# Will this change to a Trainium2 kernel pass its check?

The kernel runs 3 model parts in a row (glmedge, zamba, falcon3) on the 8 cores of one Trainium2 chip. It is written with Tile and Bass and kept as a source tree under src/, which a build step joins into one file. The check builds it, runs it in the instruction-level simulator with the race detector on, and compares the outputs with a reference. The source before the change passes.

## The change

~~~diff
--- a/src/common/vectors.py
+++ b/src/common/vectors.py
@@ -3,29 +3,29 @@
 PLAN = [
     ("rows", "const", 4864, [32, 128], BF16), ("vec", "const", 5120, [128, 32], F32), ("heads", "const", 5248, [128, 3, 8], BF16),
     ("gain", "const", 5312, [128, 16], BF16), ("gainf", "const", 5344, [128, 16], F32), ("wdt", "const", 5408, [128, 16, 8], BF16),
-    ("cosn", "const", 5664, [128, 3, 32], BF16), ("sinn", "const", 5856, [128, 3, 32], BF16), ("xown", "state", 12288, [128, 3, 256], BF16),
+    ("cosn", "const", 5664, [128, 3, 32], BF16), ("sinn", "const", 5856, [128, 3, 32], BF16),
 ]
 GM, ZA, GO, FA, COS, SIN, TAPS = 0, 2, 4, 8, 10, 11, 12
-SMALL = 16 * 12
+SMALL = 16 * 11
 def gain(k):
     k.sp.dma_start(out=k.t.gain[:], in_=k.ins["glmedge_g_a"].rearrange("(p k) -> p k", k=16)).then_inc(k.s.early, 16)
 def angles(k):
     for tile, name in ((k.t.cosn, "cos"), (k.t.sinn, "sin")):
         k.sp.dma_start(out=tile[:], in_=k.ins["glmedge_" + name].rearrange("(p b) i -> p b i", b=3)).then_inc(k.s.angles, 16)
+def taps(k):
+    pid, taps = k.act.partition_id(), k.ins["zamba_taps"]
+    rows = k.t.rows[TAPS:TAPS + 20, :]
+    k.act.dma_start(out=rows[0:16], in_=taps[:, bass.ds(pid * 512, 512)].rearrange("j (b c) -> b j c", b=4)).then_inc(k.s.small, 16)
+    pg = taps[:, 4096:4608].rearrange("j (i c) -> j i c", i=2)[:, :, bass.ds(pid // 2 * 64, 64)]
+    k.act.dma_start(out=rows[16:20].rearrange("j (i c) -> j i c", i=2), in_=pg).then_inc(k.s.small, 16)
 def load(k):
     t, ins = k.t, k.ins
     put = lambda out, source: k.sp.dma_start(out=out, in_=source).then_inc(k.s.small, 16)
-    put(t.xown[:], ins["glmedge_x"].rearrange("(b p) d -> p b d", p=128)[:, :, bass.ds(k.pid * 256, 256)])
     for row, n, name in ((GM, 2, "glmedge_g_m"), (ZA, 2, "zamba_g_a"), (GO, 4, "zamba_g_o"), (FA, 2, "falcon3_g_a")):
         put(t.rows[row:row + n, :], ins[name].rearrange("(m p) -> m p", p=128))
     yield
     put(t.rows[COS:COS + 1, :], ins["falcon3_cos"][:, :])
     put(t.rows[SIN:SIN + 1, :], ins["falcon3_sin"][:, :])
-    taps, pair = ins["zamba_taps"], k.pid // 2
-    put(t.rows[TAPS:TAPS + 16, :], taps[:, bass.ds(k.pid * 512, 512)].rearrange("j (b c) -> b j c", b=4))
-    pg = taps[:, 4096:4608].rearrange("j (i c) -> j i c", i=2)[:, :, bass.ds(pair * 64, 64)]
-    put(t.rows[TAPS + 16:TAPS + 20, :].rearrange("j (i c) -> j i c", i=2), pg)
-    yield
     for i, name in enumerate(("dt_bias", "a_log", "skip")):
         put(t.heads[:, i, :], ins["zamba_" + name][:].unsqueeze(0).to_broadcast([128, 8]))
     yield
--- a/src/glmedge/order.py
+++ b/src/glmedge/order.py
@@ -32,11 +32,13 @@
     qkv.project(k, 2, qkv.Q0)
     attention.mix(k, 0)
     prep.own(k)
-    attend(k, 1)
+    attention.scores(k, 1)
     qkv.project(k, 2, qkv.Q1)
+    attention.exponents(k, 1)
     qkv.values(k, 2)
+    attention.divide(k, 1)
+    qkv.rotate(k, 2)
     attention.transpose(k, 1)
-    qkv.rotate(k, 2)
     attention.mix(k, 1)
     attend(k, 2)
     oproj.project(k, 0)
--- a/src/glmedge/prep.py
+++ b/src/glmedge/prep.py
@@ -1,3 +1,4 @@
+import concourse.bass as bass
 from src.common import consts, norm, vectors
 from src.common.types import AF, BF16, OP
 from src.glmedge import config
@@ -57,7 +58,7 @@
     k.pe.wait_ge(s.small, vectors.SMALL)
     for m in range(2):
         for b in range(3):
-            k.pe.transpose(half[:, m * 384 + b * 128:m * 384 + (b + 1) * 128], t.xown[:, b, m * 128:(m + 1) * 128], t.ident[:])
+            k.pe.transpose(half[:, m * 384 + b * 128:m * 384 + (b + 1) * 128], t.x[:, b, bass.ds(k.own * 256 + m * 128, 128)], t.ident[:])
     vectors.turn(k, half[:, 768:800])
     k.act.wait_ge(s.vec_pe, 1)
     k.act.copy(t.vec[:], half[:, 768:800]).then_inc(s.own_act, 1)
--- a/src/schedule.py
+++ b/src/schedule.py
@@ -19,13 +19,16 @@
     prep.fetch(k, 1)
     stream.emit(k, [kv])
     prep.fetch(k, 2)
-    k.pid = k.sp.partition_id()
     stream.emit(k, [q])
     vectors.angles(k)
     small = vectors.load(k)
-    for load in (o, gate, up):
+    for load in (o, gate):
         stream.emit(k, [load])
         next(small)
+    stream.emit(k, [up])
+    vectors.taps(k)
+    k.own = k.pe.partition_id()
+    k.pid = k.sp.partition_id()
     for layer_loads in (zloads.pair, loads.late, vectors.steps, zloads.early, floads.keys, zloads.last, floads.loads, floads.last):
         stream.emit(k, layer_loads(k))
     k.act.preload_act_table_set(norm.TABLE)
~~~

## Review

The change moves the tap loads to the act queue, drops the xown tile and reorders attention steps. In src/glmedge/prep.py the transposes now read t.x in place of t.xown. What waits stand before those transposes, and which lines write or fetch t.x?

~~~text
$ cat -n src/glmedge/prep.py | sed -n '1,80p'
1	from src.common import consts, norm, vectors
2	from src.common.types import AF, BF16, OP
3	from src.glmedge import config
4	BANKS = (0, 1, 6, 7)
5	def fetch(k, b):
6	    sem = (k.s.x0, k.s.x1, k.s.x2)[b]
7	    k.sp.dma_start(out=k.t.x[:, b, :], in_=k.ins["glmedge_x"][b * 128:(b + 1) * 128, :]).then_inc(sem, 16)
8	def gain(k):
9	    t, s = k.t, k.s
10	    k.dve.wait_ge(s.early, 16)
11	    k.dve.tensor_copy(t.gainf[:], t.gain[:]).then_inc(s.tab_dve, 1)
12	def double(k):
13	    t, s = k.t, k.s
14	    k.dve.wait_ge(s.angles, 32)
15	    for to, of in ((t.cosd, t.cosn), (t.sind, t.sinn)):
16	        k.dve.tensor_copy(to[:, :, 0:64].rearrange("p b (i two) -> p b i two", two=2), of[:].unsqueeze(3).to_broadcast([128, 3, 32, 2])).then_inc(s.tab_dve, 1)
17	def transpose(k, b):
18	    t, s = k.t, k.s
19	    chunks = t.x[:, b, :].rearrange("p (q k) -> p q k", k=16)
20	    if b == 0:
21	        k.pe.wait_ge(s.const_dve, consts.IDENT)
22	        k.dve.wait_ge(s.tab_dve, 1)
23	    k.pe.wait_ge((s.x0, s.x1, s.x2)[b], 16)
24	    for g in range(4):
25	        n, half = 4 * b + g, k.bank[BANKS[g]][:].bitcast(BF16)
26	        if n >= 4:
27	            k.pe.wait_ge(s.prep_dve, n - 3)
28	        for i in range(4):
29	            last = k.pe.transpose(half[:, i * 128:(i + 1) * 128], chunks[:, :, 4 * g + i], t.ident[:])
30	        last.then_inc(s.prep_pe, 1)
31	        k.dve.wait_ge(s.prep_pe, n + 1)
32	        k.dve.tensor_tensor(out=t.xg[:, 4 * g:4 * g + 4, b * 128:(b + 1) * 128], in0=half[:, 0:512].rearrange("p (i t) -> p i t", i=4),
33	                            in1=t.gainf[:, 4 * g:4 * g + 4].unsqueeze(2).to_broadcast([128, 4, 128]), op=OP.mult).then_inc(s.prep_dve, 1)
34	def statistics(k, b):
35	    k.act.wait_ge((k.s.x0, k.s.x1, k.s.x2)[b], 16)
36	    k.act.wait_ge(k.s.stat_act, b)
37	    k.act.activation(k.t.junk[:], k.t.x[:, b, :], AF.Square, accum_out=k.t.ss[:, b:b + 1]).then_inc(k.s.stat_act, 1)
38	    k.act.wait_ge(k.s.stat_act, b + 1)
39	    k.act.wait_ge(k.s.const_dve, consts.IDENT)
40	    norm.root(k, slice(b, b + 1), config.FEATURES, config.EPS, 2 * b)
41	def scale_tables(k):
42	    k.dve.wait_ge(k.s.tab_act, 1)
43	    k.dve.wait_ge(k.s.bc_act, 3)
44	    rows = k.t.bc[:, 0:3, :].rearrange("p b t -> p (b t)").unsqueeze(1).to_broadcast([128, 2, 384])
45	    k.dve.tensor_tensor(out=k.t.tables[:], in0=k.t.tables[:], in1=rows, op=OP.mult).then_inc(k.s.tab_dve, 1)
46	def turn_tables(k):
47	    t, s, half = k.t, k.s, k.bank[4][:].bitcast(BF16)
48	    k.pe.wait_ge(s.tab_dve, 3)
49	    for i, of in enumerate((t.cosd, t.sind)):
50	        for b in range(3):
51	            last = k.pe.transpose(half[:, (3 * i + b) * 128:(3 * i + b + 1) * 128], of[:, b, :], t.ident[:])
52	    last.then_inc(s.tab_pe, 1)
53	    k.act.wait_ge(s.tab_pe, 1)
54	    k.act.copy(t.tables[:].rearrange("p i (q b) -> p i b q", b=3), half[:, 0:768].rearrange("p (i b q) -> p i b q", i=2, b=3)).then_inc(s.tab_act, 1)
55	def own(k):
56	    t, s, half = k.t, k.s, k.bank[5][:].bitcast(BF16)
57	    k.pe.wait_ge(s.small, vectors.SMALL)
58	    for m in range(2):
59	        for b in range(3):
60	            k.pe.transpose(half[:, m * 384 + b * 128:m * 384 + (b + 1) * 128], t.xown[:, b, m * 128:(m + 1) * 128], t.ident[:])
61	    vectors.turn(k, half[:, 768:800])
62	    k.act.wait_ge(s.vec_pe, 1)
63	    k.act.copy(t.vec[:], half[:, 768:800]).then_inc(s.own_act, 1)
64	    k.act.copy(t.xT[:], half[:, 0:768].rearrange("p (m t) -> p m t", m=2)).then_inc(s.own_act, 1)
65	    k.pool.wait_ge(s.own_act, 2)
66	    for m in range(2):
67	        k.pool.tensor_scalar(out=t.xTg[:, m, :], in0=t.xT[:, m, :], scalar1=t.vec[:, vectors.GM + m:vectors.GM + m + 1], scalar2=None, op0=OP.mult).then_inc(s.own_pool, 1)
~~~

Only the hunk in the change has been printed so far of src/glmedge/order.py, where attend(k, 1) is split into scores, exponents and divide. What does attend consist of, and what is the complete order of the steps around the change?

~~~text
$ cat -n src/glmedge/order.py | sed -n '1,70p'
1	from src.common import clock, norm
2	from src.glmedge import attention, down, ffn, oproj, prep, qkv
3	from src.zamba import prep as zprep
4	FRONT, REAR = (0, 1), (2, 3)
5	def emit(k):
6	    clock.keep(k, 24, 7)
7	    for b in range(2):
8	        prep.transpose(k, b)
9	        prep.statistics(k, b)
10	    qkv.project(k, 0, qkv.K)
11	    qkv.project(k, 0, qkv.V)
12	    prep.transpose(k, 2)
13	    prep.statistics(k, 2)
14	    qkv.project(k, 1, qkv.K)
15	    qkv.project(k, 1, qkv.V)
16	    qkv.project(k, 0, qkv.Q0)
17	    qkv.project(k, 0, qkv.Q1)
18	    prep.double(k)
19	    prep.turn_tables(k)
20	    norm.spread(k, 0, 5, 6, 3)
21	    prep.scale_tables(k)
22	    qkv.values(k, 0)
23	    qkv.project(k, 1, qkv.Q0)
24	    qkv.rotate(k, 0)
25	    qkv.project(k, 1, qkv.Q1)
26	    qkv.values(k, 1)
27	    qkv.project(k, 2, qkv.K)
28	    attend(k, 0)
29	    qkv.project(k, 2, qkv.V)
30	    qkv.rotate(k, 1)
31	    attention.transpose(k, 0)
32	    qkv.project(k, 2, qkv.Q0)
33	    attention.mix(k, 0)
34	    prep.own(k)
35	    attend(k, 1)
36	    qkv.project(k, 2, qkv.Q1)
37	    qkv.values(k, 2)
38	    attention.transpose(k, 1)
39	    qkv.rotate(k, 2)
40	    attention.mix(k, 1)
41	    attend(k, 2)
42	    oproj.project(k, 0)
43	    oproj.residual(k, 0)
44	    attention.transpose(k, 2)
45	    oproj.hand_over(k, 0)
46	    attention.mix(k, 2)
47	    for b in (1, 2):
48	        oproj.project(k, b)
49	        oproj.residual(k, b)
50	        oproj.hand_over(k, b)
51	    oproj.tell(k)
52	    feed(k, 0)
53	    feed(k, 1)
54	    feed(k, 2)
55	    feed(k, 3)
56	    feed(k, 4)
57	    down.project(k, 0, FRONT + REAR)
58	    feed(k, 5)
59	    zprep.emit(k)
60	    down.project(k, 1, FRONT + REAR)
61	    down.add(k, 0)
62	    down.project(k, 2, (0,))
63	    down.hand_over(k, 0)
64	    down.project(k, 2, (1, 2, 3))
65	    down.add(k, 1)
66	def attend(k, b):
67	    attention.scores(k, b)
68	    attention.exponents(k, b)
69	    attention.divide(k, b)
70	def feed(k, f):
~~~

The two excerpts showed that own waits on PE for s.small only and transpose waits PE for s.x0, s.x1 and s.x2, and that attend is scores, exponents and divide. What does the whole of src/common/vectors.py count on s.small, and where are its yields?

~~~text
$ cat -n src/common/vectors.py | sed -n '1,60p'
1	import concourse.bass as bass
2	from src.common.types import BF16, F32
3	PLAN = [
4	    ("rows", "const", 4864, [32, 128], BF16), ("vec", "const", 5120, [128, 32], F32), ("heads", "const", 5248, [128, 3, 8], BF16),
5	    ("gain", "const", 5312, [128, 16], BF16), ("gainf", "const", 5344, [128, 16], F32), ("wdt", "const", 5408, [128, 16, 8], BF16),
6	    ("cosn", "const", 5664, [128, 3, 32], BF16), ("sinn", "const", 5856, [128, 3, 32], BF16), ("xown", "state", 12288, [128, 3, 256], BF16),
7	]
8	GM, ZA, GO, FA, COS, SIN, TAPS = 0, 2, 4, 8, 10, 11, 12
9	SMALL = 16 * 12
10	def gain(k):
11	    k.sp.dma_start(out=k.t.gain[:], in_=k.ins["glmedge_g_a"].rearrange("(p k) -> p k", k=16)).then_inc(k.s.early, 16)
12	def angles(k):
13	    for tile, name in ((k.t.cosn, "cos"), (k.t.sinn, "sin")):
14	        k.sp.dma_start(out=tile[:], in_=k.ins["glmedge_" + name].rearrange("(p b) i -> p b i", b=3)).then_inc(k.s.angles, 16)
15	def load(k):
16	    t, ins = k.t, k.ins
17	    put = lambda out, source: k.sp.dma_start(out=out, in_=source).then_inc(k.s.small, 16)
18	    put(t.xown[:], ins["glmedge_x"].rearrange("(b p) d -> p b d", p=128)[:, :, bass.ds(k.pid * 256, 256)])
19	    for row, n, name in ((GM, 2, "glmedge_g_m"), (ZA, 2, "zamba_g_a"), (GO, 4, "zamba_g_o"), (FA, 2, "falcon3_g_a")):
20	        put(t.rows[row:row + n, :], ins[name].rearrange("(m p) -> m p", p=128))
21	    yield
22	    put(t.rows[COS:COS + 1, :], ins["falcon3_cos"][:, :])
23	    put(t.rows[SIN:SIN + 1, :], ins["falcon3_sin"][:, :])
24	    taps, pair = ins["zamba_taps"], k.pid // 2
25	    put(t.rows[TAPS:TAPS + 16, :], taps[:, bass.ds(k.pid * 512, 512)].rearrange("j (b c) -> b j c", b=4))
26	    pg = taps[:, 4096:4608].rearrange("j (i c) -> j i c", i=2)[:, :, bass.ds(pair * 64, 64)]
27	    put(t.rows[TAPS + 16:TAPS + 20, :].rearrange("j (i c) -> j i c", i=2), pg)
28	    yield
29	    for i, name in enumerate(("dt_bias", "a_log", "skip")):
30	        put(t.heads[:, i, :], ins["zamba_" + name][:].unsqueeze(0).to_broadcast([128, 8]))
31	    yield
32	def steps(k):
33	    k.sp.dma_start(out=k.t.wdt[:], in_=k.ins["zamba_w_dt"].rearrange("(k p) c -> p k c", p=128)).then_inc(k.s.steps, 16)
34	    return []
35	def turn(k, half):
36	    k.pe.wait_ge(k.s.small, SMALL)
37	    k.pe.transpose(half, k.t.rows[:], k.t.ident[0:32, 0:32]).then_inc(k.s.vec_pe, 1)
~~~

In src/glmedge/prep.py the x tile is filled on sp by fetch and read by transpose, statistics and now own. Which other lines in src/ place, read or write the x tile, the xown tile, or use k.pid and partition_id?

~~~text
$ grep -rnE 't\.x\b|"x"|xown|\.pid|partition_id|k\.own\b|self\.own|bass\.ds' src
src/schedule.py:22:    k.pid = k.sp.partition_id()
src/common/vectors.py:6:    ("cosn", "const", 5664, [128, 3, 32], BF16), ("sinn", "const", 5856, [128, 3, 32], BF16), ("xown", "state", 12288, [128, 3, 256], BF16),
src/common/vectors.py:18:    put(t.xown[:], ins["glmedge_x"].rearrange("(b p) d -> p b d", p=128)[:, :, bass.ds(k.pid * 256, 256)])
src/common/vectors.py:24:    taps, pair = ins["zamba_taps"], k.pid // 2
src/common/vectors.py:25:    put(t.rows[TAPS:TAPS + 16, :], taps[:, bass.ds(k.pid * 512, 512)].rearrange("j (b c) -> b j c", b=4))
src/common/vectors.py:26:    pg = taps[:, 4096:4608].rearrange("j (i c) -> j i c", i=2)[:, :, bass.ds(pair * 64, 64)]
src/build.py:67:        self.own = bound(n for n in self.tree.body if n not in self.drop)
src/build.py:71:        if name in self.own:
src/build.py:93:            if not local(n.id) and (n.id in self.own or n.id in self.names):
src/build.py:110:        if isinstance(n, (ast.FunctionDef, ast.AsyncFunctionDef, ast.ClassDef)) and not local(n.name) and n.name in self.own:
src/zamba/loads.py:11:    u, group = k.ins["zamba_w_u"].rearrange("(k p) c -> p k c", p=128), k.pid // 2
src/zamba/loads.py:13:    return [(plan.PG, (k.s.oproj_pe, 3), [(to[:, :, 64 * i:64 * i + 64], u[:, :, bass.ds(group * 64 + c, 64)]) for i, c in enumerate((4096, 4352))])]
src/zamba/loads.py:17:    return _halves(k, plan.V, u[:, :, bass.ds(k.pid * 512, 512)], ((s.qkv_pe, 3), (s.ffn_pe, 6))) + _halves(k, plan.Z, z, (None, None))
src/glmedge/plan.py:3:    ("x", "gather", 12384, [128, 3, 2048], BF16), ("xg", "gather", 24768, [128, 16, 384], BF16),
src/glmedge/prep.py:7:    k.sp.dma_start(out=k.t.x[:, b, :], in_=k.ins["glmedge_x"][b * 128:(b + 1) * 128, :]).then_inc(sem, 16)
src/glmedge/prep.py:19:    chunks = t.x[:, b, :].rearrange("p (q k) -> p q k", k=16)
src/glmedge/prep.py:37:    k.act.activation(k.t.junk[:], k.t.x[:, b, :], AF.Square, accum_out=k.t.ss[:, b:b + 1]).then_inc(k.s.stat_act, 1)
src/glmedge/prep.py:60:            k.pe.transpose(half[:, m * 384 + b * 128:m * 384 + (b + 1) * 128], t.xown[:, b, m * 128:(m + 1) * 128], t.ident[:])
~~~

The order file showed that attend(k, 1) is followed by the Q1 projection, values, transpose, rotate and mix, which the change interleaves differently. Which banks and semaphores do scores, exponents, divide, transpose and mix use in src/glmedge/attention.py?

~~~text
$ cat -n src/glmedge/attention.py | sed -n '1,80p'
1	from src.common import consts, exchange, softmax
2	from src.common.types import BF16
3	from src.glmedge import config
4	def scores(k, b):
5	    t, s, n = k.t, k.s, (b + 1) * 128
6	    if b == 0:
7	        k.pe.wait_ge(s.const_pool, consts.MASKS)
8	        k.pe.wait_ge(s.prep_dve, 12)
9	    k.pe.wait_ge(s.qkv_dve, 3 * b + 3)
10	    for h in range(2):
11	        ps, u = k.bank[6 + h], 2 * b + h
12	        if b > 0:
13	            k.pe.wait_ge(s.att_act, u - 1)
14	        k.pe.matmul(ps[:, :n], t.rot[:, 1 + h, b * 128:(b + 1) * 128], t.rot[:, 0, :n], start=True, stop=False)
15	        k.pe.matmul(ps[:, n - 128:n], t.ident[:], t.mask[:], start=False, stop=True).then_inc(s.att_pe, 1)
16	def exponents(k, b):
17	    t, s, n, two = k.t, k.s, (b + 1) * 128, slice(2 * b, 2 * b + 2)
18	    k.dve.wait_ge(s.att_pe, 2 * b + 2)
19	    softmax.shift(k, k.psum[:, 6:8, 0:n], [t.stat[:, i, two] for i in range(4)], config.SCALE, s.att_max, 2 * b)
20	    k.act.wait_ge(s.att_max, 2 * b + 2)
21	    for u in (2 * b, 2 * b + 1):
22	        softmax.exponent(k, t.p[:, u, :n], k.bank[6 + u % 2][:, :n], t.stat[:, 1, u:u + 1], t.stat[:, 2, u:u + 1], config.SCALE).then_inc(s.att_act, 1)
23	def divide(k, b):
24	    t, s, n, two = k.t, k.s, (b + 1) * 128, slice(2 * b, 2 * b + 2)
25	    k.dve.wait_ge(s.att_act, 2 * b + 2)
26	    rows = [(t.p[:, u, :n], t.stat[:, 3, u:u + 1]) for u in (2 * b, 2 * b + 1)]
27	    softmax.divide(k, rows, [t.stat[:, i, two] for i in range(4)], s.att_dve, 3 * b)
28	def transpose(k, b):
29	    t, s, half = k.t, k.s, k.bank[0][:].bitcast(BF16)
30	    k.pe.wait_ge(s.prep_dve, 12)
31	    k.pe.wait_ge(s.att_pt, b)
32	    for h in range(2):
33	        k.pe.wait_ge(s.att_dve, 3 * b + h + 2)
34	        for r in range(b + 1):
35	            last = k.pe.transpose(half[:, h * 384 + r * 128:h * 384 + (r + 1) * 128], t.p[:, 2 * b + h, r * 128:(r + 1) * 128], t.ident[:])
36	    last.then_inc(s.att_tp, 1)
37	    k.act.wait_ge(s.att_tp, b + 1)
38	    k.act.copy(t.pT[:, :, 0:b + 1, b * 128:(b + 1) * 128], half[:, 0:768].rearrange("p (h r t) -> p h r t", h=2, r=3)[:, :, 0:b + 1, :]).then_inc(s.att_pt, 1)
39	def mix(k, b):
40	    t, s, ps = k.t, k.s, k.bank[1]
41	    k.pe.wait_ge(s.v_act, b + 1)
42	    k.pe.wait_ge(s.att_mix, b)
43	    k.pe.wait_ge(s.att_pt, b + 1)
44	    for h in range(2):
45	        for r in range(b + 1):
46	            last = k.pe.matmul(ps[:, h * 128:(h + 1) * 128], t.v[:, r, :], t.pT[:, h, r, b * 128:(b + 1) * 128], start=r == 0, stop=r == b)
47	    last.then_inc(s.att_pv, 1)
48	    k.act.wait_ge(s.att_pv, b + 1)
49	    k.act.copy(t.m_mix[:, b, :], ps[:, 0:256]).then_inc(s.att_mix, 1)
50	    k.pool.wait_ge(s.att_mix, b + 1)
51	    if b == 0:
52	        k.pool.wait_ge(s.entered, 16)
53	    exchange.send(k, exchange.MIX, b, t.m_mix[:, b, :], s.sent)
~~~

The order file also calls qkv.project, qkv.values and qkv.rotate between the split attention steps. Which banks, counters and engines do these use in src/glmedge/qkv.py?

~~~text
$ cat -n src/glmedge/qkv.py | sed -n '1,80p'
1	from src.common import consts, matmul, stream
2	from src.common.types import AF, OP
3	from src.glmedge import plan
4	K, Q0, Q1, V = range(4)
5	def project(k, b, i):
6	    t, s, ps = k.t, k.s, k.bank[2 + b % 2]
7	    kv, q = stream.view(k, plan.WKV, 2, 16, 128), stream.view(k, plan.WQ, 16, 256)
8	    x, out = t.xg[:, :, b * 128:(b + 1) * 128], ps[:, i * 128:(i + 1) * 128]
9	    if i == K:
10	        if b == 0:
11	            k.pe.wait_ge(s.full[plan.WKV], 32)
12	        elif b == 2:
13	            k.pe.wait_ge(s.v_act, 1)
14	        k.pe.wait_ge(s.prep_dve, 4 * b + 4)
15	    elif (i, b) == (Q0, 0):
16	        k.pe.wait_ge(s.full[plan.WQ], 32)
17	    if i == V:
18	        matmul.run(k, out, [(x[:, c, :], kv[:, 1, c, :]) for c in range(16)])
19	        return
20	    w = kv[:, 0] if i == K else q[:, :, i * 128 - 128:i * 128]
21	    last = matmul.run(k, out, [(w[:, c, :], x[:, c, :]) for c in range(16)])
22	    if i < Q1:
23	        return
24	    last.then_inc(s.qkv_pe, 1)
25	    k.act.wait_ge(s.qkv_pe, b + 1)
26	    if b == 2:
27	        k.act.wait_ge(s.qkv_dve, 3)
28	    k.act.copy(t.raw[:, b % 2], ps[:, 0:384].rearrange("p (i t) -> p i t", i=3)).then_inc(s.qkv_act, 1)
29	def rotate(k, b):
30	    t, s, ps = k.t, k.s, k.bank[4]
31	    three, cols = [128, 3, 128], slice(b * 128, (b + 1) * 128)
32	    table = lambda i: t.tables[:, i, cols].unsqueeze(1).to_broadcast(three)
33	    k.pe.wait_ge(s.const_dve, consts.PERM)
34	    k.pe.wait_ge(s.tab_act, 1)
35	    k.pe.wait_ge(s.qkv_act, b + 1)
36	    k.pe.wait_ge(s.qkv_dve, 3 * b)
37	    k.pe.matmul(ps[:, 0:384], t.perm[:], t.raw[:, b % 2].rearrange("p i t -> p (i t)"), start=True, stop=True).then_inc(s.perm_pe, 1)
38	    k.dve.wait_ge(s.qkv_act, b + 1)
39	    k.dve.wait_ge(s.tab_dve, 4)
40	    k.dve.wait_ge(s.qkv_dve, 3 * b)
41	    k.dve.tensor_tensor(out=t.ra[:], in0=t.raw[:, b % 2], in1=table(0), op=OP.mult).then_inc(s.qkv_dve, 1)
42	    k.dve.wait_ge(s.perm_pe, b + 1)
43	    k.dve.tensor_tensor(out=t.rb[:], in0=ps[:, 0:384].rearrange("p (i t) -> p i t", i=3), in1=table(1), op=OP.mult).then_inc(s.qkv_dve, 1)
44	    k.dve.wait_ge(s.qkv_dve, 3 * b + 2)
45	    k.dve.tensor_tensor(out=t.rot[:, :, cols], in0=t.ra[:], in1=t.rb[:], op=OP.add).then_inc(s.qkv_dve, 1)
46	def values(k, b):
47	    k.act.wait_ge(k.s.norm_act, 2 * b + 2)
48	    k.act.activation(k.t.v[:, b, :], k.bank[2 + b % 2][:, 384:512], AF.Copy, scale=k.t.rs[:, b:b + 1]).then_inc(k.s.v_act, 1)
~~~

Those lines showed xown in the state region at 12288 and x in the gather region at 12384, SMALL counting 12 transfers with two yields before the heads loads, and raw, v and bank indices of the reordered steps. Which other tiles are placed in the gather, state and const regions, at which offsets?

~~~text
$ grep -rnE '"(gather|state|const|ffn|stream|work|attn)[a-z]*", *[0-9]+' src
src/common/norm.py:4:    ("ss", "state", 13824, [128, 12], F32), ("rs", "state", 13888, [128, 12], F32), ("eight", "state", 13952, [128, 8], F32),
src/common/norm.py:5:    ("bc", "state", 9216, [128, 6, 128], F32),
src/common/outputs.py:3:PLAN = [("nat", "state", 12288, [128, 3, 256], BF16)]
src/common/consts.py:3:    ("ident", "const", 0, [128, 128], BF16), ("identf", "const", 256, [128, 128], F32), ("tri", "const", 768, [128, 128], F32),
src/common/consts.py:4:    ("onesf", "const", 1280, [128, 128], F32), ("ones", "const", 1792, [128, 128], BF16), ("mask", "const", 2048, [128, 128], BF16),
src/common/consts.py:5:    ("maskT", "const", 2304, [128, 128], BF16), ("perm", "const", 2560, [128, 128], BF16), ("pick", "const", 2816, [128, 8, 128], BF16),
src/common/consts.py:6:    ("eps6", "const", 6112, [128, 1], F32), ("eps5", "const", 6144, [128, 1], F32),
src/common/vectors.py:4:    ("rows", "const", 4864, [32, 128], BF16), ("vec", "const", 5120, [128, 32], F32), ("heads", "const", 5248, [128, 3, 8], BF16),
src/common/vectors.py:5:    ("gain", "const", 5312, [128, 16], BF16), ("gainf", "const", 5344, [128, 16], F32), ("wdt", "const", 5408, [128, 16, 8], BF16),
src/common/vectors.py:6:    ("cosn", "const", 5664, [128, 3, 32], BF16), ("sinn", "const", 5856, [128, 3, 32], BF16), ("xown", "state", 12288, [128, 3, 256], BF16),
src/common/exchange.py:10:    ("g_mix", "gather", 0, [128, 3, 8, 256], BF16), ("g_x2", "gather", 0, [128, 3, 8, 258], BF16),
src/common/exchange.py:11:    ("g_x1", "gather", 12384, [128, 3, 8, 258], BF16), ("g_part", "gather", 24768, [128, 3, 8, 258], BF16),
src/zamba/plan.py:4:    ("zs", "gather", 20576, [128, 2, 512], BF16),
src/zamba/plan.py:9:    ("ga", "state", 0, [128, 512], BF16), ("gg", "state", 1024, [128, 512], BF16), ("gq", "state", 2048, [128, 4, 128], BF16),
src/zamba/plan.py:10:    ("zy", "state", 3072, [128, 2, 128], F32), ("nrun", "state", 4096, [128, 384], BF16), ("th", "state", 4864, [128, 512], BF16),
src/zamba/plan.py:11:    ("dx", "state", 5888, [128, 3, 8], F32), ("dl", "state", 5984, [128, 3, 8], F32), ("dt", "state", 6080, [128, 3, 8], F32),
src/zamba/plan.py:12:    ("dh", "state", 6176, [128, 3, 8], F32), ("da", "state", 6272, [128, 3, 8], F32), ("dr", "state", 6368, [128, 3, 8], F32),
src/zamba/plan.py:13:    ("split", "state", 6464, [128, 2, 3, 24], BF16), ("ea", "state", 6752, [128, 8], F32), ("skip", "state", 6784, [128, 4], BF16),
src/zamba/plan.py:14:    ("go", "state", 6816, [128, 4], BF16), ("run", "state", 6848, [128, 384], BF16),
src/glmedge/plan.py:3:    ("x", "gather", 12384, [128, 3, 2048], BF16), ("xg", "gather", 24768, [128, 16, 384], BF16),
src/glmedge/plan.py:4:    ("xT", "state", 0, [128, 2, 384], BF16), ("xTg", "state", 1536, [128, 2, 384], F32), ("x1", "state", 4608, [128, 2, 384], F32),
src/glmedge/plan.py:5:    ("x2", "state", 7680, [128, 2, 384], BF16), ("hid", "message", 12928, [128, 6, 384], BF16),
~~~

The plan showed x at gather 12384 and exchange.py line 11 puts g_x1 at gather 12384 too, so x and g_x1 share bytes. Which send, credit and wait does src/common/exchange.py use to guard g_x1 against early arrival?

~~~text
$ cat -n src/common/exchange.py | sed -n '1,75p'
1	from src.common.types import BF16, F32, GROUPS, I32
2	MIX, X1, PART, X2, ZPART = range(5)
3	KIND = ("mix", "x1", "part", "x2", "zpart")
4	TO_EACH = (False, False, True, False, True)
5	WIDTH = (256, 258, 258, 258, 258)
6	BYTES = 3 * 3 * 8 * 258 * 2
7	SPARE = 12384
8	CREDITS = 2
9	PLAN = [
10	    ("g_mix", "gather", 0, [128, 3, 8, 256], BF16), ("g_x2", "gather", 0, [128, 3, 8, 258], BF16),
11	    ("g_x1", "gather", 12384, [128, 3, 8, 258], BF16), ("g_part", "gather", 24768, [128, 3, 8, 258], BF16),
12	    ("m_mix", "message", 0, [128, 3, 256], BF16), ("m_x1", "message", 1536, [128, 3, 258], BF16),
13	    ("m_x2", "message", 3104, [128, 3, 258], BF16), ("m_part", "message", 4672, [128, 2, 8, 258], BF16),
14	]
15	def place(k, kind, b):
16	    return (k.t.g_mix, k.t.g_x1, k.t.g_part, k.t.g_x2, k.t.g_part)[kind][:, b]
17	def sums(k, kind, b):
18	    return place(k, kind, b)[:, :, 256:258].bitcast(F32).rearrange("p r o -> p (r o)")
19	def enter(k):
20	    k.pool.remote_sem_update_broadcast(k.s.entered, k.s.told, bir_kernel_barrier=GROUPS)
21	def to_all(k, out, message, here, sent):
22	    k.pool.remote_dma_broadcast_einops(out.bitcast(I32), message.bitcast(I32), remote_sem=here, local_sem=sent, repeat="R p c -> S p R c")
23	def to_columns(k, out, message, here, sent):
24	    k.pool.remote_dma_broadcast_einops(out.bitcast(I32), message.bitcast(I32), remote_sem=here, local_sem=sent, repeat="R p c -> S p (R c)")
25	def to_each(k, out, message, here, sent):
26	    k.pool.remote_dma_broadcast_einops(out.bitcast(I32), message.bitcast(I32), remote_sem=here, local_sem=sent, rearrange="R p S c -> S p R c")
27	def send(k, kind, b, message, sent):
28	    out, here = place(k, kind, b)[:, :, 0:message.shape[-1]], k.s.recv[kind][b]
29	    if TO_EACH[kind]:
30	        to_each(k, out, message, here, sent)
31	    else:
32	        to_all(k, out, message, here, sent)
33	def tell(k, c, kind):
34	    k.pool.remote_sem_update_broadcast(k.s.credit[c], k.s.told, release=[place(k, kind, b) for b in range(3)])
~~~

The order file sends x1 through oproj.hand_over after project and residual, while own now reads x after mix(k, 0). Which waits stand before the x1 sending in src/glmedge/oproj.py?

~~~text
$ cat -n src/glmedge/oproj.py | sed -n '1,70p'
1	from src.common import exchange, matmul, norm, stream, vectors
2	from src.common.types import AF, OP
3	from src.glmedge import plan
4	def bank(k, b):
5	    return k.bank[3 - b % 2]
6	def _squares(k, b):
7	    return k.t.sq[:, b % 2]
8	def project(k, b):
9	    s, w = k.s, stream.view(k, plan.WO, 16, 256)
10	    if b == 0:
11	        k.pe.wait_ge(s.full[plan.WO], 32)
12	    k.pe.wait_ge(s.v_act, (2, 3, 3)[b])
13	    if b == 2:
14	        k.pe.wait_ge(s.oproj_dve, 3)
15	    k.pe.wait_ge(s.recv[exchange.MIX][b], 16)
16	    heads = exchange.place(k, exchange.MIX, b)
17	    for m in range(2):
18	        pairs = [(w[:, c, m * 128:(m + 1) * 128], heads[:, c // 2, c % 2 * 128:c % 2 * 128 + 128]) for c in range(16)]
19	        last = matmul.run(k, bank(k, b)[:, m * 128:(m + 1) * 128], pairs)
20	    last.then_inc(s.oproj_pe, 1)
21	def residual(k, b):
22	    t, s, cols, ps = k.t, k.s, slice(b * 128, (b + 1) * 128), bank(k, b)
23	    k.dve.wait_ge(s.own_pool, 2)
24	    k.dve.wait_ge(s.oproj_pe, b + 1)
25	    k.dve.tensor_tensor(out=t.x1[:, :, cols], in0=ps[:, 0:256].rearrange("p (m t) -> p m t", m=2), in1=t.xT[:, :, cols], op=OP.add).then_inc(s.oproj_dve, 1)
26	    for m in range(2):
27	        k.dve.scalar_tensor_tensor(out=t.m_x1[:, b, m * 128:(m + 1) * 128], in0=ps[:, m * 128:(m + 1) * 128], scalar=t.vec[:, vectors.GM + m:vectors.GM + m + 1],
28	                                   in1=t.xTg[:, m, cols], op0=OP.mult, op1=OP.add).then_inc(s.oproj_dve, 1)
29	    k.act.wait_ge(s.oproj_dve, 3 * b + 1)
30	    if b == 2:
31	        k.act.wait_ge(s.ss_pe, 1)
32	    k.act.activation(_squares(k, b), t.x1[:, :, cols], AF.Square).then_inc(s.oproj_act, 1)
33	def hand_over(k, b):
34	    s, ps = k.s, k.bank[5][:, 448 + b:449 + b]
35	    if b == 0:
36	        k.pe.wait_ge(s.own_act, 2)
37	    k.pe.wait_ge(s.oproj_act, b + 1)
38	    norm.partial(k, _squares(k, b), ps)
39	    norm.attach(k, b + 1, ps, k.t.m_x1[:, b, 256:])
40	    k.pool.wait_ge(s.ss_dve, b + 1)
41	    exchange.send(k, exchange.X1, b, k.t.m_x1[:, b, :], s.sent)
42	def tell(k):
43	    k.pool.wait_ge(k.s.oproj_pe, 3)
44	    exchange.tell(k, 0, exchange.MIX)
~~~

The exponents and divide steps call src/common/softmax.py with att_max and att_dve bases. Which increments and self-waits does each helper make, so that the split order can be checked?

~~~text
$ cat -n src/common/softmax.py | sed -n '1,40p'
1	from src.common.types import AF, AX, OP
2	def shift(k, scores, stat, scale, sem, before):
3	    k.dve.tensor_reduce(out=stat[0], in_=scores, axis=AX.X, op=OP.max).then_inc(sem, 1)
4	    k.dve.wait_ge(sem, before + 1)
5	    k.dve.tensor_scalar(out=stat[1], in0=stat[0], scalar1=-scale, scalar2=None, op0=OP.mult).then_inc(sem, 1)
6	def exponent(k, weights, scores, shift, total, scale):
7	    return k.act.activation(weights, scores, AF.Exp, bias=shift, scale=scale, accum_out=total)
8	def divide(k, rows, stat, sem, before):
9	    k.dve.reciprocal(stat[3], stat[2]).then_inc(sem, 1)
10	    k.dve.wait_ge(sem, before + 1)
11	    for weights, inverse in rows:
12	        k.dve.tensor_scalar(out=weights, in0=weights, scalar1=inverse, scalar2=None, op0=OP.mult).then_inc(sem, 1)
~~~

Exchange line 11 and plan line 3 overlap g_x1 with x, send has no receiver wait, and the path to hand_over(0) waits recv MIX 0 but nothing from a peer's own; the softmax counts stay in order. Hand_over in oproj.py line 33 goes through norm.partial and norm.attach before the X1 send, which were not yet opened. Do these helpers in src/common/norm.py wait for anything that a peer sends after its own?

~~~text
$ cat -n src/common/norm.py | sed -n '1,60p'
1	from src.common.types import AF, F32
2	TABLE = "natural_log_exp_and_others"
3	PLAN = [
4	    ("ss", "state", 13824, [128, 12], F32), ("rs", "state", 13888, [128, 12], F32), ("eight", "state", 13952, [128, 8], F32),
5	    ("bc", "state", 9216, [128, 6, 128], F32),
6	]
7	def eps_tile(k, eps):
8	    return {1e-6: k.t.eps6, 1e-5: k.t.eps5}[eps]
9	def gathered(k, n, parts, width, eps):
10	    k.act.wait_ge(k.s.norm_act, 3 * n - 3)
11	    k.act.activation(k.t.eight[:], parts, AF.Copy, accum_out=k.t.ss[:, n:n + 1]).then_inc(k.s.norm_act, 1)
12	    root(k, slice(n, n + 1), width, eps, 3 * n - 2)
13	def root(k, cols, width, eps, before):
14	    t, s = k.t, k.s
15	    k.act.wait_ge(s.norm_act, before)
16	    k.act.activation(t.rs[:, cols], t.ss[:, cols], AF.Ln, bias=eps_tile(k, eps)[:], scale=1.0 / width).then_inc(s.norm_act, 1)
17	    k.act.wait_ge(s.norm_act, before + 1)
18	    k.act.activation(t.rs[:, cols], t.rs[:, cols], AF.Exp, scale=-0.5).then_inc(s.norm_act, 1)
19	def spread(k, n, bank, ready, count=1, first=0):
20	    t, s, ps = k.t, k.s, k.bank[bank][:, first:first + 128 * count]
21	    k.pe.wait_ge(s.norm_act, ready)
22	    k.pe.wait_ge(s.bc_act, n)
23	    for i in range(count):
24	        last = k.pe.matmul(ps[:, i * 128:(i + 1) * 128], t.rs[:, n + i:n + i + 1].to_broadcast([128, 128]), t.identf[:], start=True, stop=True)
25	    last.then_inc(s.norm_pe, count)
26	    k.act.wait_ge(s.norm_pe, n + count)
27	    k.act.copy(t.bc[:, n % 6:n % 6 + count, :], ps.rearrange("p (i t) -> p i t", i=count)).then_inc(s.bc_act, count)
28	def partial(k, squares, out, last=True):
29	    blocks = squares.shape[1]
30	    for m in range(blocks):
31	        ins = k.pe.matmul(out, squares[:, m, :], k.t.ones[:, 0:1], start=m == 0, stop=m == blocks - 1)
32	    if last:
33	        ins.then_inc(k.s.ss_pe, 1)
34	def attach(k, count, ps, message):
35	    k.dve.wait_ge(k.s.ss_pe, count)
36	    k.dve.tensor_copy(message.bitcast(F32), ps).then_inc(k.s.ss_dve, 1)
~~~

In norm.py partial has no wait and attach waits only on the local counter ss_pe; they increment ss_pe and ss_dve. Is the read of x in own, left unordered against a peer's X1 block 0, what the check reports?

## Verdict

1. The change drops xown, so own on PE reads t.x; it moves two tap loads to the act queue and interleaves attention and qkv steps.
2. Count: SMALL falls to 11 transfers: 4 rows, cos, sin, 2 taps, 3 heads. Two next(small) calls reach the heads yield. The PE waits in own and turn want the full total.
3. Reordering: DVE order stays shift, divide, rotate; rotate(2) waits qkv_act 3, and the Q1 copy precedes exponents on act. Bank 4 is guarded by qkv_dve 6. No cycle seen.
4. Memory: x lies at gather 12384, as does g_x1. Block 0 of g_x1 covers 8*258*2 = 4128 bytes, all of x block 0 (4096 bytes) and 32 bytes of block 1.
5. Before, the PE transposes and act statistics read x ahead of the MIX 0 send; own read xown in the state region.
6. Now own follows mix(k, 0). A peer's X1 block 0 needs recv MIX 0 (oproj line 15); send takes no credit. MIX 0 leaves after att_mix 1, not after own.
7. Core p reads bytes 512p to 512p+512 of block 0, while slot p-1 ends at 516p, so a peer's slot overlaps there for p of 1 or more. Blocks 1 and 2 need MIX 1, after own on PE.
8. The PE register offset stays open. Step 6 weighs most: data race.

Forecast: data race.

## The check

~~~text
tile_stack_glmedge_zamba_falcon3.py: 46 modules, 1614 lines
E   concourse.bass_interp.WorkerRaceCondition: Worker process crashed during simulation: 1 (exit code 1), 4 (exit code 1), 5 (exit code 1), 7 (exit code 1), 8 (exit code 1)
E   Worker 1 raised bass_rust.RaceCondition: Multi-core race on timed_kernel/g_x1_119: prior op issued by core 0, current op issued by core 7 (detected on core 0)
E   WRITE(timed_kernel/g_x1_119) without proper synchronization with prior op READ(timed_kernel/x_128) which is core 0 PE instruction #269, but this WRITE is only synchronized with core 0 PE instructions through #267.
E   Prior Instruction I-754 :  PE Matmult out=[dt.bfloat16@psum_set+5248:[[8192, 128], [1, 128]]] in=[dt.bfloat16@timed_kernel/ident_94_set:[[128, 128], [1, 128]], dt.bfloat16@timed_kernel/x_128_set:R[PE_tmp_4461][[6144, 128], [1, 128]]] start_tensor_calc=True stop_tensor_calc=True is_transpose=True tile_size=(128, 128) tile_position=(0, 0)  layer=timed_kernel
E   Current Instruction I-921 :  PL RemoteDMABroadcastHostgenTriggerAnt wait:S[ss_dve]>=1 out=[dt.int32@timed_kernel/g_x1_119_set:[[3096, 128], [1, 1032]]] in=[dt.int32@timed_kernel/m_x1_122_set:[[387, 128], [1, 129]]] contiguous_bytes=516 remote_sem=216 remote_sem_name=recv_x10 local_sem_update=SyncUpdate(sync_type='semaphore', id=194, ant_name='sent', update_mode='sem-add-imm', update_value=16, update_reg=None) src_stride_d=0 src_stride_i=262144 src_stride_j=0 dst_stride_s=516 dst_stride_i=262144 dst_stride_j=0 dim_i=128 dim_j=1 dst_shared=False cce=0 cce_dtype=0 replica_group_size=8 port_peer_only=False  layer=timed_kernel
E   Prior READ AP: PhysicalAccessPattern(ap=[[6144, 128], [1, 128]], offset=2048, dtype=dt.bfloat16, dynamic_ap_info=None, memref='timed_kernel/x_128', memsetref='timed_kernel/x_128_set', shape_register=None, bass_ap=None)
E   Current WRITE AP: PhysicalAccessPattern(ap=[[3096, 128], [1, 129]], offset=903, dtype=dt.int32, dynamic_ap_info=None, memref='timed_kernel/g_x1_119', memsetref='timed_kernel/g_x1_119_set', shape_register=None, bass_ap=None)
E   Shadow view of prior READ:334
E   Shadow view of current WRITE:518
E   Prior Instruction Traceback:
E     File "test_sim_stack_glmedge_zamba_falcon3.py", line 1161, in test_tile_stack_glmedge_zamba_falcon3
E       _rtest()
E     File "test_sim_stack_glmedge_zamba_falcon3.py", line 867, in test_tile_stack_glmedge_zamba_falcon3
E       _ret = tile_stack_glmedge_zamba_falcon3_kernel(tc, ins, outs)
E     File "src/main.py:16, in tile_stack_glmedge_zamba_falcon3_kernel
E       schedule__run(tc, ins, outs)
E     File "src/schedule.py:150, in schedule__run
E       glmedge_order__emit(k)
E     File "src/glmedge/order.py:34, in glmedge_order__emit
E       glmedge_prep__own(k)
E     File "src/glmedge/prep.py:61, in glmedge_prep__own
E       k.pe.transpose(half[:, m * 384 + b * 128:m * 384 + (b + 1) * 128], t.x[:, b, glmedge_prep__bass.ds(k.own * 256 + m * 128, 128)], t.ident[:])
E   Current Instruction Traceback:
E     File "test_sim_stack_glmedge_zamba_falcon3.py", line 1161, in test_tile_stack_glmedge_zamba_falcon3
E       _rtest()
E     File "test_sim_stack_glmedge_zamba_falcon3.py", line 867, in test_tile_stack_glmedge_zamba_falcon3
E       _ret = tile_stack_glmedge_zamba_falcon3_kernel(tc, ins, outs)
E     File "src/main.py:16, in tile_stack_glmedge_zamba_falcon3_kernel
E       schedule__run(tc, ins, outs)
E     File "src/schedule.py:150, in schedule__run
E       glmedge_order__emit(k)
E     File "src/glmedge/order.py:47, in glmedge_order__emit
E       glmedge_oproj__hand_over(k, 0)
E     File "src/glmedge/oproj.py:41, in glmedge_oproj__hand_over
E       common_exchange__send(k, common_exchange__X1, b, k.t.m_x1[:, b, :], s.sent)
E     File "src/common/exchange.py:32, in common_exchange__send
E       common_exchange__to_all(k, out, message, here, sent)
E     File "src/common/exchange.py:22, in common_exchange__to_all
E       k.pool.remote_dma_broadcast_einops(out.bitcast(common_types__I32), message.bitcast(common_types__I32), remote_sem=here, local_sem=sent, repeat="R p c -> S p R c")
E     File "concourse/bass.py", line 830, in remote_dma_broadcast_einops
E   (The other workers' errors are in this exception's `raised`, and on stderr.)
1 failed
~~~

## Finding the cause

The check reported a data race: core 7's X1 block 0 write to g_x1 against core 0's PE read of x in own. The cause is the position of own after mix(k, 0). Does placing own ahead of mix(k, 0) order the read before the MIX 0 message and clear the check?

The message names a WRITE to g_x1 by core 7, sent at oproj.py line 41, against core 0's PE READ of x in own. The read starts at element 2048 (byte 4096, block 1); slot 7 of g_x1 starts at 903*4 = 3612 and holds 516 bytes, so it ends at 4128. Both tiles start at gather 12384. Core 7 can send X1 block 0 once recv MIX 0 is full (oproj.py line 15). Core 0's MIX 0 follows its own mix(k, 0) on PE, through att_pv and att_mix, but order.py calls prep.own after mix(k, 0), so the send covers PE only up to mix. The replacement of xown by x in the transposes of own set it off.

~~~diff
--- a/src/glmedge/order.py
+++ b/src/glmedge/order.py
@@ -30,8 +30,8 @@
     qkv.rotate(k, 1)
     attention.transpose(k, 0)
     qkv.project(k, 2, qkv.Q0)
+    prep.own(k)
     attention.mix(k, 0)
-    prep.own(k)
     attention.scores(k, 1)
     qkv.project(k, 2, qkv.Q1)
     attention.exponents(k, 1)
~~~

The kernel likely passes. Own's six PE reads of x then precede the mix matmul whose att_pv increment leads to MIX 0, so a peer's X1 block 0 follows them. Bank 5 is likely still safe, since scores(0) already waits for qkv_dve 3, which follows bc_act 3 on DVE.

~~~text
tile_stack_glmedge_zamba_falcon3.py: 46 modules, 1614 lines
Relative error of output 0 in the simulator: 4.443e-03
Relative error of output 1 in the simulator: 6.790e-03
Relative error of output 2 in the simulator: 7.848e-03
1 passed
~~~

The fix was run again with one part left out at a time (lines of the changed kernel):
- src/glmedge/order.py:33: needed; without it: E   concourse.bass_interp.DeadlockException: Deadlock detected!
- src/glmedge/order.py:34: needed; without it: E   concourse.bass_interp.WorkerRaceCondition: Worker process crashed during simulation: 1 (exit code 1), 2 (exit code 1), 3 (exit code 1), 4 (exit code 1), 5 (exit code 1), 6 (exit code 1), 7 (exit c

## Why

The tiles x and g_x1 both start at gather offset 12384, and the change lets prep.own read x on PE where it had read xown in the state region. In src/glmedge/order.py own followed attention.mix(k, 0), whose att_pv and att_mix lead to the MIX 0 message. A peer's X1 block 0 waits for recv MIX 0, which does not cover this core's own, so its write was unordered with the read. The check raised RaceCondition: core 7's write to g_x1 against core 0's PE read of x, instruction 269, with the write synchronized only through 267. Moving own ahead of mix(k, 0), with the rest of the change kept, passed.

In these runs, PE reads of x issued before mix(k, 0) held against the peers' X1 writes, and own's read of x issued after it raced.

Read before the verdict: src/glmedge/prep.py:1-80, src/glmedge/order.py:1-70, src/common/vectors.py:1-60, src/glmedge/attention.py:1-80, src/glmedge/qkv.py:1-80, src/common/exchange.py:1-75, src/glmedge/oproj.py:1-70, src/common/softmax.py:1-40, src/common/norm.py:1-60.
